# Will this change to a Trainium2 kernel pass its check?

The kernel runs 3 model parts in a row (nomic, lumina, bloom560) on the 8 cores of one Trainium2 chip. It is written with Tile and Bass and kept as a source tree under src/, which a build step joins into one file. The check builds it, runs it in the instruction-level simulator with the race detector on, and compares the outputs with a reference. The source before the change passes.

## The change

~~~diff
--- a/src/nomic/out_proj.py
+++ b/src/nomic/out_proj.py
@@ -44,15 +44,15 @@
         mark.wait(pe)
         turned = core.pe.by(transposes(core, [(ps[k % 2][:, k // 2, at:at + rows], t[f"n_xhat_{name}"][0:rows, 128 * k:128 * (k + 1)]) for k in range(KD)]))
     turned.wait(v)
+    marks = []
     for k in range(KD):
         out, gain, bias = t["n_x1T"][:, 0, k, :], core.params.col("n_g_a", k), core.params.col("n_b_a", k)
         if k % 2:
-            a = core.on_act(out, ps[1][:, k // 2, :], "Identity", (turned,), scale=gain, bias=bias)
+            marks.append(core.on_act(out, ps[1][:, k // 2, :], "Identity", (turned,), scale=gain, bias=bias))
         else:
-            d = core.dve.by(v.tensor_scalar(out, ps[0][:, k // 2, :], gain, bias, core.alu.mult, core.alu.add))
-    banks[0].give(d)
-    banks[1].give(a)
-    return a, d
+            marks.append(core.dve.by(v.tensor_scalar(out, ps[0][:, k // 2, :], gain, bias, core.alu.mult, core.alu.add)))
+        banks[k % 2].give(marks[-1])
+    return marks
 def natural(core):
     t, v = core.t, core.nc.vector
     core.stream.need(v, "n_rows")
@@ -63,5 +63,5 @@
     return mark
 def send(core, exchange, marks):
     t = core.t
-    return exchange.post("n_x1T", lambda r: [(r ^ 1, t["n_x1T"][:, 1, :, :], t["n_x1T"][:, 0, :, :])], marks)
+    return exchange.post("n_x1T", lambda r: [(r ^ 1, t["n_x1T"][:, 1, :, :], t["n_x1T"][:, 0, :, :])], marks[-2:])
 
~~~

## Review

The diff rewrites the end of a function in src/nomic/out_proj.py so that banks[k % 2].give runs once per k instead of once per bank, and the function now returns a list. This look reads the whole file: what are banks, ps and KD, and which callers does the file itself show?

~~~text
$ cat -n src/nomic/out_proj.py | sed -n '1,67p'
1	from src.common.banks import half_words
2	from src.common.mm import accumulate, transposes
3	from src.common.norms import rstd, stats
4	from src.nomic.config import BLOCK, D, EPS, KD, MAIN, REST
5	HALF = D // 2
6	ROWS = ((REST, MAIN, "rest"), (MAIN, 0, "main"))
7	def project(core, arrived):
8	    t, pe, c = core.t, core.nc.tensor, core.c
9	    core.stream.need(pe, "n_wo", "n_x_own")
10	    tiles = []
11	    for n, (rows, at, name) in enumerate(ROWS):
12	        for j in range(2):
13	            tiles.append((rows, at, slice(HALF * j, HALF * (j + 1)), name, core.banks.slot[2 * n + j].take(pe)[0:rows, 0:HALF]))
14	    def add(ks, **kw):
15	        for rows, at, cols, _, ps in tiles:
16	            accumulate(core, ps, [(t["n_mixT"][:, k, at:at + rows], t["n_wo"][:, k, cols]) for k in ks], start=False, **kw)
17	            yield core.pe.by(core.last_matmul)
18	    for rows, at, cols, name, ps in tiles:
19	        accumulate(core, ps, [(c["ident"][0:rows, 0:rows], t[f"n_x_{name}"][0:rows, cols])], stop=False)
20	    arrived[0].wait(pe)
21	    list(add((1, 4), stop=False))
22	    for m in arrived[1:]:
23	        m.wait(pe)
24	    marks = list(add((0, 2, 3, 5)))
25	    return [([tiles[2 * n][4], tiles[2 * n + 1][4]], marks[2 * n + 1]) for n in range(2)]
26	def normalize(core, tiles):
27	    t, v, pe = core.t, core.nc.vector, core.nc.tensor
28	    ready = []
29	    for (rows, at, name), (halves, done), mo in zip(ROWS, tiles, t["n_mo"]):
30	        agg = stats(core, mo, rows, halves, [done])
31	        inv = rstd(core, mo, rows, EPS, [agg])
32	        inv.wait(v)
33	        agg.wait(v)
34	        hat = t[f"n_xhat_{name}"]
35	        for j in range(2):
36	            mark = core.dve.by(v.tensor_scalar(hat[0:rows, HALF * j:HALF * (j + 1)], halves[j], mo.mean(rows), mo.inv(rows),
37	                                               core.alu.subtract, core.alu.mult))
38	        for j in range(2):
39	            core.banks.slot[(2 if name == "main" else 0) + j].give(mark)
40	        ready.append(mark)
41	    banks = core.banks.slot[4], core.banks.slot[5]
42	    ps = [half_words(b.take(pe))[:, 0:KD // 2 * BLOCK].rearrange("p (k c) -> p k c", c=BLOCK) for b in banks]
43	    for (rows, at, name), mark in zip(ROWS, ready):
44	        mark.wait(pe)
45	        turned = core.pe.by(transposes(core, [(ps[k % 2][:, k // 2, at:at + rows], t[f"n_xhat_{name}"][0:rows, 128 * k:128 * (k + 1)]) for k in range(KD)]))
46	    turned.wait(v)
47	    for k in range(KD):
48	        out, gain, bias = t["n_x1T"][:, 0, k, :], core.params.col("n_g_a", k), core.params.col("n_b_a", k)
49	        if k % 2:
50	            a = core.on_act(out, ps[1][:, k // 2, :], "Identity", (turned,), scale=gain, bias=bias)
51	        else:
52	            d = core.dve.by(v.tensor_scalar(out, ps[0][:, k // 2, :], gain, bias, core.alu.mult, core.alu.add))
53	    banks[0].give(d)
54	    banks[1].give(a)
55	    return a, d
56	def natural(core):
57	    t, v = core.t, core.nc.vector
58	    core.stream.need(v, "n_rows")
59	    for rows, at, name in ROWS:
60	        hat, x1 = t[f"n_xhat_{name}"], t[f"n_x1_{name}"]
61	        core.dve.by(v.tensor_mul(x1[0:rows, :], hat[0:rows, :], t["n_rows"][0:rows, 0, :])).wait(v)
62	        mark = core.dve.by(v.tensor_add(x1[0:rows, :], x1[0:rows, :], t["n_rows"][0:rows, 1, :]))
63	    return mark
64	def send(core, exchange, marks):
65	    t = core.t
66	    return exchange.post("n_x1T", lambda r: [(r ^ 1, t["n_x1T"][:, 1, :, :], t["n_x1T"][:, 0, :, :])], marks)
~~~

Banks are core.banks.slot[4] and slot[5], and the file shows no caller; KD comes from src/nomic/config.py. Hazards to settle: repeated give on one bank, the longer list reaching whoever takes the return value of normalize, and marks[-2:] if send is given something else. Who calls normalize, send and the other functions of out_proj, and what is KD?

~~~text
$ grep -rnE 'out_proj|normalize\(|\bsend\(|def give|def take|^ *KD\b|, KD\b.*=|KD =|n_x1T|def half_words' src
src/bloom/config.py:2:KD = D // 128
src/bloom/flow.py:14:    b_cache.out_projection(core, [core.pe.mark()])
src/bloom/cache.py:39:def out_projection(core, after):
src/common/arena.py:21:    def take(self, name, shape, dtype, life=None):
src/common/banks.py:22:def half_words(view):
src/common/sems.py:23:    def take(self, *engs):
src/common/sems.py:28:    def give(self, *marks):
src/nomic/config.py:2:KD = D // 128
src/nomic/flow.py:16:from src.nomic import out_proj as n_out
src/nomic/flow.py:71:    arrived = n_att.send(core, exchange, att.scaled)
src/nomic/flow.py:80:    marks = n_out.normalize(core, tiles)
src/nomic/flow.py:81:    came = n_out.send(core, exchange, marks)
src/nomic/flow.py:92:    y_main = n_fin.normalize(core, 0, MAIN, "main", *main)
src/nomic/flow.py:94:    xn = l_hand.normalize(core, y_main)
src/nomic/flow.py:99:    y_rest = n_fin.normalize(core, 1, REST, "rest", *rest)
src/nomic/flow.py:108:    l_in.out_projection(core, core.kt_ready)
src/nomic/plan.py:29:    a.take("n_x1T", [128, 2, KD, BLOCK], BF16, (N_OUT, N_FFN))
src/nomic/finish.py:4:def normalize(core, n, rows, name, halves, done):
src/nomic/attention.py:17:def send(core, exchange, scaled):
src/nomic/ffn.py:19:    parts = [(marks, [t["n_x1T"][:, s, k, :] for k in range(KD)], BLOCK) for s, marks in enumerate((ready, (came,)))]
src/nomic/ffn.py:22:    rhs = [t["n_x1T"][:, :, k, :] for k in range(KD)]
src/nomic/out_proj.py:26:def normalize(core, tiles):
src/nomic/out_proj.py:48:        out, gain, bias = t["n_x1T"][:, 0, k, :], core.params.col("n_g_a", k), core.params.col("n_b_a", k)
src/nomic/out_proj.py:64:def send(core, exchange, marks):
src/nomic/out_proj.py:66:    return exchange.post("n_x1T", lambda r: [(r ^ 1, t["n_x1T"][:, 1, :, :], t["n_x1T"][:, 0, :, :])], marks)
src/lumina/handover.py:5:def normalize(core, y_ready):
src/lumina/config.py:2:KD, KX = D // 128, D // 256
src/lumina/flow.py:10:from src.lumina import out_proj as l_out
src/lumina/flow.py:41:    arrived = l_att.send(core, exchange, att.scaled)
src/lumina/flow.py:44:    marks = l_out.normalize(core, x2)
src/lumina/inputs.py:26:def out_projection(core, after):
src/lumina/attention.py:15:def send(core, exchange, scaled):
src/lumina/out_proj.py:26:        done = core.pe.by(accumulate(core, ps, [(t["l_mixT"][:, k, :], t["l_wo"][:, k, cols]) for k in range(8, KD)], start=False))
src/lumina/out_proj.py:32:def normalize(core, ready):
~~~

src/nomic/flow.py line 80 takes marks from normalize and line 81 hands them to send; src/nomic/ffn.py line 19 reads n_x1T with a tuple of ready marks. This look reads flow.py around those lines: where else does marks go, and what runs on the engines between?

~~~text
$ cat -n src/nomic/flow.py | sed -n '56,112p'
56	    rope.flush()
57	    for kt in tiles:
58	        n_qkv.value(core, vring, kt)
59	    core.dve.mark().wait(pe)
60	    padded.wait(pe)
61	    core.pin_table()
62	    came.left.wait(v)
63	    n_in.ffn(core, [*core.now(), came.left])
64	    l_in.modulation(core)
65	    att = n_att.bound(core)
66	    att.begin((0, 1), [lambda: l_prep.spread(core)])
67	    att.open()
68	    core.act.mark().wait(pe)
69	    att.run()
70	    core.banks.unwide(att.wide)
71	    arrived = n_att.send(core, exchange, att.scaled)
72	    core.warm(core.banks.slot[7], 6)
73	    core.params.turn(core.banks.slot[4])
74	    core.params.ready.wait(act)
75	    scond = l_mod.condition(core)
76	    core.pin_table()
77	    l_prep.turn(core, core.banks.ring(5, 6), core.dve.mark())
78	    tiles = n_out.project(core, arrived)
79	    l_mod.matvec(core, range(5), scond)
80	    marks = n_out.normalize(core, tiles)
81	    came = n_out.send(core, exchange, marks)
82	    mod_came = l_mod.share(core, exchange, l_mod.matvec(core, range(5, 9), scond))
83	    x1 = n_out.natural(core)
84	    fold = l_fold.Fold(core, mod_came)
85	    hid = n_ffn.hidden(core, marks, came, fold.between)
86	    b_cache.load_keys(core, [core.pe.mark()])
87	    main_came, rest_came = n_ffn.sibling(core, exchange, hid)
88	    core.pin_table()
89	    x1.wait(pe)
90	    main, rest = n_ffn.own(core, main_came, rest_came)
91	    fed = core.pe.mark()
92	    y_main = n_fin.normalize(core, 0, MAIN, "main", *main)
93	    l_fold.gate_rows(core, 0)
94	    xn = l_hand.normalize(core, y_main)
95	    l_fold.biases(core).wait(act)
96	    own = l_hand.turn(core, core.banks.slot[4], xn)
97	    near, far = l_hand.share(core, exchange, own)
98	    l_fold.gate_rows(core, 1)
99	    y_rest = n_fin.normalize(core, 1, REST, "rest", *rest)
100	    lefts = [main_came.left, rest_came.left, *(m.left for m in arrived)]
101	    core.l_padded = l_att.surround(core, exchange, [*core.now(), *lefts])
102	    y_came = n_fin.gather(core, exchange, [y_main, y_rest, far])
103	    core.l_units = l_ffn.Units(core)
104	    banks = core.banks.ring(0, 1, 2, 3)
105	    core.kt_ready = [b_cache.turn(core, banks, two) for two in range(8)][-2:]
106	    core.stream.hold(far)
107	    core.l_units.load(7, [fed, *lefts])
108	    l_in.out_projection(core, core.kt_ready)
109	    core.l_units.load(2, [*core.kt_ready, *lefts])
110	    return (own, *near), far, y_came
~~~

The same grep pointed to src/nomic/ffn.py lines 19 and 22 as the readers of n_x1T in matmul inputs. This look reads that file: how is ready used, once as a whole, or entry by entry against the KD slices?

~~~text
$ cat -n src/nomic/ffn.py | sed -n '1,60p'
1	from src.common.glu import copy_out, first_tiles, tile
2	from src.common.mm import accumulate
3	from src.common.sems import Ring, Slot
4	from src.nomic.config import BLOCK, D, FT, KD, MAIN, REST, UNIT
5	HALF = D // 2
6	OWN, SIB, RESTS = slice(0, MAIN), slice(MAIN, 2 * MAIN), slice(2 * MAIN, UNIT)
7	def _tile(core, m):
8	    t, dests = core.t, []
9	    for first, n, at in ((0, MAIN, 0), (MAIN, REST, 2 * MAIN)):
10	        cols = t["n_hidT"][:, m, at:at + 2 * n].rearrange("p (i j) -> p i j", j=n)
11	        dests.append((cols, lambda view, a=first, n=n: view.rearrange("p (i j) -> p i j", j=BLOCK)[:, :, a:a + n]))
12	    cols = slice(128 * m, 128 * (m + 1))
13	    return [[t[name][:, k, cols] for k in range(KD)] for name in ("n_wg", "n_wu")], dests
14	def hidden(core, ready, came, between):
15	    t, pe = core.t, core.nc.tensor
16	    core.stream.need(pe, "n_wg", "n_wu")
17	    core.glu_banks = core.banks.ring(4, 5, 6, 7)
18	    silu = Ring(Slot(t["n_silu"][:, i, :]) for i in range(2))
19	    parts = [(marks, [t["n_x1T"][:, s, k, :] for k in range(KD)], BLOCK) for s, marks in enumerate((ready, (came,)))]
20	    (w0, d0), (w1, d1) = _tile(core, 0), _tile(core, 1)
21	    mark = first_tiles(core, [w0, w1], parts, silu, [d0, d1])
22	    rhs = [t["n_x1T"][:, :, k, :] for k in range(KD)]
23	    for m in range(2, FT):
24	        (gate, up), dests = _tile(core, m)
25	        mark = tile(core, gate, up, rhs, UNIT, silu, dests)
26	        between(m)
27	    return mark
28	def _down(core, which, rows, first, close):
29	    t, pe, out = core.t, core.nc.tensor, []
30	    for j in range(2):
31	        cols = slice(HALF * j, HALF * (j + 1))
32	        ps = core.banks.slot[first + j].take(pe)[0:rows, 0:HALF]
33	        accumulate(core, ps, [(t["n_hidT"][:, k, which], t["n_wd"][:, k, cols]) for k in range(FT)], stop=close)
34	        out.append((ps, core.pe.by(core.last_matmul)))
35	    return out
36	def sibling(core, exchange, ready):
37	    t = core.t
38	    core.stream.need(core.nc.tensor, "n_wd")
39	    ready.wait(core.nc.tensor)
40	    marks = []
41	    for j, (ps, done) in enumerate(_down(core, SIB, MAIN, 0, True)):
42	        marks.append(copy_out(core, j, t["n_part_main"][:, HALF * j:HALF * (j + 1)], ps, done))
43	        core.banks.slot[j].give(marks[-1])
44	    main = exchange.post("n_rs_main", lambda r: [(r ^ 1, t["n_rs_main"][:, :], t["n_part_main"][:, :])], marks)
45	    marks = []
46	    core.n_rests = _down(core, RESTS, 2 * REST, 2, True)
47	    for j, (ps, done) in enumerate(core.n_rests):
48	        marks.append(copy_out(core, j, t["n_part_rest"][REST:2 * REST, HALF * j:HALF * (j + 1)], ps[REST:2 * REST, :], done))
49	    rest = exchange.post("n_rs_rest", lambda r: [(r ^ 1, t["n_rs_rest"][:, :], t["n_part_rest"][REST:2 * REST, :])], marks)
50	    return main, rest
51	def own(core, main_came, rest_came):
52	    t, pe, c = core.t, core.nc.tensor, core.c
53	    mains = _down(core, OWN, MAIN, 0, False)
54	    out = []
55	    for rows, halves, came, name in ((MAIN, mains, main_came, "main"), (REST, core.n_rests, rest_came, "rest")):
56	        came.wait(pe)
57	        for j, (ps, _) in enumerate(halves):
58	            cols = slice(HALF * j, HALF * (j + 1))
59	            ident = c["ident"][0:rows, 0:rows]
60	            pairs = [(ident, t[f"n_x1_{name}"][0:rows, cols]), (ident, t[f"n_rs_{name}"][0:rows, cols])]
~~~

Besides send, marks goes to n_ffn.hidden at flow.py line 85; ffn.py line 19 puts the whole list beside KD slices, and line 21 passes parts to first_tiles, imported from src/common/glu.py. Does first_tiles pair the marks with the slices, or wait for each of them first, and what takes the banks there?

~~~text
$ cat -n src/common/glu.py | sed -n '1,60p'
1	from src.common.mm import accumulate
2	def tile(core, gate, up, rhs, width, silu, dests, between=lambda: None):
3	    pe = core.nc.tensor
4	    banks, done = [core.glu_banks.next(), core.glu_banks.next()], []
5	    for bank, weights in zip(banks, (gate, up)):
6	        ps = bank.take(pe)[:, 0:width]
7	        shaped = ps if len(rhs[0].shape) == 2 else ps.rearrange("p (a b) -> p a b", b=rhs[0].shape[-1])
8	        pairs = list(zip(weights, rhs))
9	        half = len(pairs) // 2
10	        accumulate(core, shaped, pairs[:half], stop=False)
11	        between()
12	        done.append(core.pe.by(accumulate(core, shaped, pairs[half:], start=False)))
13	        between()
14	    return _activate(core, banks, done, width, silu, dests)
15	def _activate(core, banks, done, width, silu, dests):
16	    v, s = core.nc.vector, silu.next()
17	    s.take(core.nc.scalar)
18	    act = core.on_act(s.view[:, 0:width], banks[0].view[:, 0:width], "Silu", (done[0],))
19	    banks[0].give(act)
20	    done[1].wait(v)
21	    act.wait(v)
22	    for out, pick in dests:
23	        mark = core.dve.by(v.tensor_mul(out, pick(s.view[:, 0:width]), pick(banks[1].view[:, 0:width])))
24	    banks[1].give(mark)
25	    s.give(mark)
26	    return mark
27	def first_tiles(core, weights, parts, silu, dests):
28	    pe = core.nc.tensor
29	    banks, at = [[core.glu_banks.next(), core.glu_banks.next()] for _ in weights], 0
30	    for marks, rhs, width in parts:
31	        early = marks if len(marks) == len(rhs) else ()
32	        for m in marks[len(early):]:
33	            m.wait(pe)
34	        done = []
35	        for pair, slots in zip(weights, banks):
36	            for lhsT, bank in zip(pair, slots):
37	                ps = (bank.view if at else bank.take(pe))[:, at:at + width]
38	                for k, operands in enumerate(zip(lhsT, rhs)):
39	                    if early:
40	                        early[k].wait(pe)
41	                    inst = accumulate(core, ps, [operands], start=k == 0, stop=k == len(rhs) - 1)
42	                done.append(core.pe.by(inst))
43	        at += width
44	    return [_activate(core, banks[i], done[2 * i:2 * i + 2], at, silu, dests[i]) for i in range(len(weights))][-1]
45	def two_halves(core, bank, rows, lhsT, weights, out):
46	    pe, v = core.nc.tensor, core.nc.vector
47	    ps = bank.take(pe)
48	    halves = [(ps[32 * j:32 * j + rows, :], weights(slice(512 * j, 512 * (j + 1)))) for j in range(2)]
49	    for k, a in enumerate(lhsT):
50	        for half, w in halves:
51	            accumulate(core, half, [(a, w[k])], start=k == 0, stop=k == len(lhsT) - 1)
52	    core.pe.by(core.last_matmul).wait(v)
53	    for j, (half, _) in enumerate(halves):
54	        mark = core.dve.by(v.tensor_copy(out[:, 512 * j:512 * (j + 1)], half))
55	    bank.give(mark)
56	    return mark
57	def copy_out(core, on_act, out, ps, done):
58	    if on_act:
59	        return core.on_act(out, ps, "Copy", (done,))
60	    done.wait(core.nc.vector)
~~~

glu.py line 31 turns a list as long as rhs into per-slice waits: with KD marks, line 40 waits early[k] before slice k instead of every mark at line 33. So the hazards are order of marks, slot.give repeated, and waits on older counts. src/common/sems.py lines 23 and 28 define take and give: does give replace, append or refuse?

~~~text
$ cat -n src/common/sems.py | sed -n '1,60p'
1	class Mark:
2	    def __init__(self, count, n):
3	        self.count, self.n = count, n
4	    def wait(self, eng):
5	        self.count.wait(eng, self.n)
6	class Count:
7	    def __init__(self, tc, name):
8	        self.sem, self.n, self.passed = tc.alloc_semaphore(name), 0, {}
9	    def by(self, inst, step=1):
10	        inst.then_inc(self.sem, step)
11	        self.n += step
12	        return Mark(self, self.n)
13	    def mark(self):
14	        return Mark(self, self.n)
15	    def wait(self, eng, n):
16	        key = str(eng.engine)
17	        if n > self.passed.get(key, 0):
18	            eng.wait_ge(self.sem, n)
19	            self.passed[key] = n
20	class Slot:
21	    def __init__(self, view):
22	        self.view, self.owed = view, []
23	    def take(self, *engs):
24	        for mark in self.owed:
25	            for eng in engs:
26	                mark.wait(eng)
27	        return self.view
28	    def give(self, *marks):
29	        self.owed = list(marks)
30	class Ring:
31	    def __init__(self, slots):
32	        self.slots, self.turn = list(slots), 0
33	    def next(self):
34	        slot = self.slots[self.turn % len(self.slots)]
35	        self.turn += 1
36	        return slot
~~~

sems.py line 29 makes give replace the owed marks, so the last give on each bank decides, and lines 17 to 19 wait with wait_ge and skip counts already passed. Still open: whether on_act marks come from one count in order, what ring(4, 5, 6, 7) shares with slot[4] and slot[5], and who else uses these between. Where do the definitions and bank uses lie?

~~~text
$ grep -rnE 'def on_act|def ring|def post|def pin_table|Count\(|first_tiles\(|banks\.slot\[|banks\.ring\(|wait_ge|\.passed|sem_clear|def matvec' src
src/common/core.py:11:        self.pe, self.act, self.dve = Count(tc, "pe"), Count(tc, "act"), Count(tc, "dve")
src/common/core.py:14:        self.pool = Count(tc, "pool")
src/common/core.py:23:            self.counts[name] = Count(self.tc, name)
src/common/core.py:36:    def pin_table(self):
src/common/core.py:40:    def on_act(self, out, in_, func="Copy", after=(), **kw):
src/common/banks.py:9:    def ring(self, *numbers):
src/common/stream.py:5:        self.counts = [Count(tc, f"{name}{i}") for i in range(ring)]
src/common/exchange.py:38:            pool.wait_ge(m.count.sem, m.n)
src/common/exchange.py:63:            pool.wait_ge(m.count.sem, m.n)
src/common/exchange.py:68:    def post(self, name, moves, after=(), near_only=False):
src/common/exchange.py:84:                pool.wait_ge(left.sem, left.n)
src/common/sems.py:8:        self.sem, self.n, self.passed = tc.alloc_semaphore(name), 0, {}
src/common/sems.py:17:        if n > self.passed.get(key, 0):
src/common/sems.py:18:            eng.wait_ge(self.sem, n)
src/common/sems.py:19:            self.passed[key] = n
src/common/glu.py:27:def first_tiles(core, weights, parts, silu, dests):
src/nomic/flow.py:36:    core.warm(core.banks.slot[4], 8)
src/nomic/flow.py:38:    turn = core.banks.ring(6, 7)
src/nomic/flow.py:46:    rope = Rope(core, core.t["n_rope_at"], UNIT, "halves", core.banks.ring(0, 1), core.banks.ring(2, 3))
src/nomic/flow.py:49:    vring, tiles = core.banks.ring(4, 5), iter(range(10))
src/nomic/flow.py:72:    core.warm(core.banks.slot[7], 6)
src/nomic/flow.py:73:    core.params.turn(core.banks.slot[4])
src/nomic/flow.py:77:    l_prep.turn(core, core.banks.ring(5, 6), core.dve.mark())
src/nomic/flow.py:96:    own = l_hand.turn(core, core.banks.slot[4], xn)
src/nomic/flow.py:104:    banks = core.banks.ring(0, 1, 2, 3)
src/nomic/finish.py:14:        core.banks.slot[2 * n + j].give(mark)
src/nomic/attention.py:15:    att.bind(t["n_KT"], t["n_QT"], t["n_KA"], t["n_QA"], t["n_V"], dest, core.banks.wide(0, 2), core.banks.ring(4, 5, 6), core.banks.slot[7])
src/nomic/ffn.py:17:    core.glu_banks = core.banks.ring(4, 5, 6, 7)
src/nomic/ffn.py:21:    mark = first_tiles(core, [w0, w1], parts, silu, [d0, d1])
src/nomic/ffn.py:32:        ps = core.banks.slot[first + j].take(pe)[0:rows, 0:HALF]
src/nomic/ffn.py:43:        core.banks.slot[j].give(marks[-1])
src/nomic/out_proj.py:13:            tiles.append((rows, at, slice(HALF * j, HALF * (j + 1)), name, core.banks.slot[2 * n + j].take(pe)[0:rows, 0:HALF]))
src/nomic/out_proj.py:39:            core.banks.slot[(2 if name == "main" else 0) + j].give(mark)
src/nomic/out_proj.py:41:    banks = core.banks.slot[4], core.banks.slot[5]
src/nomic/prep.py:29:        core.warm(core.banks.slot[4], 2)
src/lumina/flow.py:17:    rope = Rope(core, core.t["l_rope_at"], UNIT, "pairs", core.banks.ring(0, 1), core.banks.ring(2, 3), core.banks.ring(4, 5))
src/lumina/flow.py:18:    vring = core.banks.ring(6, 7)
src/lumina/flow.py:30:    core.warm(core.banks.slot[1], 4)
src/lumina/mod.py:5:def matvec(core, tiles, ready):
src/lumina/mod.py:9:    ps = core.banks.slot[6].take(pe)
(51 lines in all)
~~~

The mod matvec takes slot[6] at src/lumina/mod.py line 9, not the two banks; src/common/core.py lines 11 and 40 hold the counts and on_act. Shared slots in ring, and the order of on_act counts, are still open. Does on_act give marks of one rising act count, and does it wait for turned before the read?

~~~text
$ cat -n src/common/core.py | sed -n '1,60p'
1	from concourse import mybir
2	from src.common.arena import Arena
3	from src.common.banks import Banks
4	from src.common.sems import Count
5	from src.common.stream import Stream
6	F32, BF16 = mybir.dt.float32, mybir.dt.bfloat16
7	class Core:
8	    def __init__(self, tc, ins):
9	        nc = self.nc = tc.nc
10	        self.tc, self.ins = tc, {name: tensor[:] for name, tensor in ins.items()}
11	        self.pe, self.act, self.dve = Count(tc, "pe"), Count(tc, "act"), Count(tc, "dve")
12	        self.arena = Arena(nc)
13	        self.banks = Banks(nc)
14	        self.pool = Count(tc, "pool")
15	        landed = {}
16	        self.stream, self.front = Stream(tc, nc.sync, "stream", 12, landed), Stream(tc, nc.scalar, "front", 12, landed)
17	        self.t, self.dram, self.counts, self.alu = {}, {}, {}, mybir.AluOpType
18	    def place(self, name, shape, dtype, offset, life):
19	        self.t[name] = self.arena.place(name, shape, dtype, offset, life)
20	        return self.t[name]
21	    def count(self, name):
22	        if name not in self.counts:
23	            self.counts[name] = Count(self.tc, name)
24	        return self.counts[name]
25	    def now(self):
26	        return [c.mark() for c in (self.pe, self.act, self.dve)]
27	    def mark_all(self, *engs):
28	        for m in self.now():
29	            for eng in engs:
30	                m.wait(eng)
31	    def warm(self, bank, n, columns=512):
32	        ps = bank.take(self.nc.tensor)
33	        self.zeros_ready.wait(self.nc.tensor)
34	        for _ in range(n):
35	            self.nc.tensor.matmul(ps[:, 0:columns], lhsT=self.t["zeros"][:, 0:128], rhs=self.t["zeros"][:, 0:columns], start=True, stop=True)
36	    def pin_table(self):
37	        self.nc.scalar.preload_act_table_set("natural_log_exp_and_others")
38	    def on_pool(self, inst):
39	        return self.pool.by(inst)
40	    def on_act(self, out, in_, func="Copy", after=(), **kw):
41	        for m in after:
42	            m.wait(self.nc.scalar)
43	        return self.act.by(self.nc.scalar.activation(out, in_, getattr(mybir.ActivationFunctionType, func), **kw))
~~~

on_act waits for turned and raises the act count, so the last two marks cover the earlier ones if each engine completes in order. send now gives marks[-2:] where it gave a and d. exchange.py line 68 defines post; does post depend on the order of after or on its length, and what do came and its left mark stand for?

~~~text
$ cat -n src/common/exchange.py | sed -n '30,96p'
30	        for moves, masks in zip(self.moves, self.masks):
31	            for (to, _, _), mask in zip(moves, masks):
32	                self.came[to] += _ones([mask])
33	    def _even(self):
34	        return len(set(self.came) - {0}) == 1 and len(set(self.own) - {0}) == 1
35	    def emit(self, pool, arm):
36	        r = rank_of(arm)
37	        for m in self.after:
38	            pool.wait_ge(m.count.sem, m.n)
39	        batch = []
40	        for (to, dst, src), mask in sorted(zip(self.moves[r], self.masks[r]), key=lambda m: die(m[0][0]) == die(r)):
41	            pa = address(arm, to)
42	            to_core = dict(rid=pa.rid, pnc=pa.pnc, write_sem=self.count.sem)
43	            if len(self.moves[r]) > 1:
44	                batch.append(bass.RemoteDMATransfer(dma_engine_mask=mask, srcs=[src], dsts=[bass.Dst(dst, **to_core)]))
45	                continue
46	            engines = [e for e in range(16) if mask >> e & 1]
47	            for i, e in enumerate(engines):
48	                pieces = [(s, [bass.Dst(d, **to_core)]) for s, d in _pieces(dst, src, i, len(engines))]
49	                batch.append(bass.RemoteDMATransfer(dma_engine_mask=1 << e, pieces=pieces))
50	        if batch:
51	            pool.remote_dma_fused(batch, local_sem=self.left.sem)
52	        else:
53	            pool.sem_inc(self.left.sem, max(self.own))
54	        if not self.came[r]:
55	            pool.sem_inc(self.count.sem, max(self.came))
56	class Chore:
57	    def __init__(self, count, build, after):
58	        self.count, self.build, self.after = count, build, after
59	        count.n += 1
60	        self.mark = Mark(count, count.n)
61	    def emit(self, pool, arm):
62	        for m in self.after:
63	            pool.wait_ge(m.count.sem, m.n)
64	        self.build(pool).then_inc(self.count.sem, 1)
65	class Exchange:
66	    def __init__(self, core):
67	        self.core, self.items = core, []
68	    def post(self, name, moves, after=(), near_only=False):
69	        p = Post(self.core.count(name), self.core.count(name + "_left"), moves, list(after), near_only)
70	        self.items.append(p)
71	        p.mark.own = p.after
72	        return p.mark
73	    def chore(self, build, after=()):
74	        c = Chore(self.core.pool, build, list(after))
75	        self.items.append(c)
76	        return c.mark
77	    def emit(self):
78	        pool = self.core.nc.gpsimd
79	        counts = {id(p.left): p.left for p in self.items if isinstance(p, Post)}
80	        for arm in pool.switch_core_id(n=256):
81	            for item in self.items:
82	                item.emit(pool, arm)
83	            for left in counts.values():
84	                pool.wait_ge(left.sem, left.n)
85	def parts_to_all(parts, rows):
86	    return lambda r: [(r ^ s, parts[rows * s:rows * (s + 1), :], parts[0:rows, :]) for s in range(1, RANKS)]
~~~

Each arm waits for every mark in after, in any order and number; but line 71 stores after as own on the returned mark, and after now holds the DVE mark first where the old tuple held the ACT mark first. Whether left matters is open. Who reads own, left or after, and by position?

~~~text
$ grep -rnE '\.own\b|\.left\b|\.after\b|class .*Mark|class Post|Slot\(|\.owed' src
src/bloom/qkv.py:8:    for m in (came, *came.own):
src/bloom/out.py:11:    for m in (came, *came.own):
src/bloom/out.py:52:    for m in (came, *came.own):
src/common/banks.py:8:        self.slot = [Slot(self.all[:, BANK * b:BANK * (b + 1)]) for b in range(8)]
src/common/banks.py:12:        ring = Ring([Slot(self.pair(b)) for b in firsts])
src/common/banks.py:14:            slot.give(*self.slot[b].owed, *self.slot[b + 1].owed)
src/common/banks.py:18:            self.slot[b].give(*slot.owed)
src/common/banks.py:19:            self.slot[b + 1].give(*slot.owed)
src/common/rope.py:14:        self.raw = Ring(Slot(region.take(f"rope_raw{i}", [128, width], BF16)) for i in range(3))
src/common/rope.py:15:        self.part = Ring(Slot(region.take(f"rope_part{i}", [128, 2, width], BF16)) for i in range(2))
src/common/rope.py:18:            self.square = Ring(Slot(region.take(f"rope_sq{i}", [128, width], BF16)) for i in range(2))
src/common/rope.py:19:            self.inv = Ring(Slot((region.take(f"rope_ln{i}", [128, width], F32), region.take(f"rope_inv{i}", [128, width], BF16))) for i in range(2))
src/common/attention.py:24:        self.probs = Ring(Slot(region.take(f"att_p{i}", [128, unit], BF16)) for i in range(7))
src/common/attention.py:25:        self.sums = Slot(sums_region.take("att_sums", [64, unit], F32))
src/common/attention.py:28:            self.kept = Slot(sums_region.take("att_kept", [128, unit], F32))
src/common/attention.py:159:            self.kept, self.copied = Slot(self.product.view[:, 0:self.unit]), self.multiplied
src/common/exchange.py:14:class Post:
src/common/exchange.py:16:        self.count, self.left, self.after, self.near_only = count, left, after, near_only
src/common/exchange.py:21:            assert self._even(), (self.came, self.own)
src/common/exchange.py:23:        left.n += max(self.own)
src/common/exchange.py:25:        self.mark.left = Mark(left, left.n)
src/common/exchange.py:28:        self.own = [_ones(masks) for masks in self.masks]
src/common/exchange.py:34:        return len(set(self.came) - {0}) == 1 and len(set(self.own) - {0}) == 1
src/common/exchange.py:37:        for m in self.after:
src/common/exchange.py:51:            pool.remote_dma_fused(batch, local_sem=self.left.sem)
src/common/exchange.py:53:            pool.sem_inc(self.left.sem, max(self.own))
src/common/exchange.py:58:        self.count, self.build, self.after = count, build, after
src/common/exchange.py:62:        for m in self.after:
src/common/exchange.py:71:        p.mark.own = p.after
src/common/exchange.py:79:        counts = {id(p.left): p.left for p in self.items if isinstance(p, Post)}
src/common/sems.py:1:class Mark:
src/common/sems.py:22:        self.view, self.owed = view, []
src/common/sems.py:24:        for mark in self.owed:
src/common/sems.py:29:        self.owed = list(marks)
src/nomic/flow.py:62:    came.left.wait(v)
src/nomic/flow.py:63:    n_in.ffn(core, [*core.now(), came.left])
src/nomic/flow.py:90:    main, rest = n_ffn.own(core, main_came, rest_came)
src/nomic/flow.py:100:    lefts = [main_came.left, rest_came.left, *(m.left for m in arrived)]
src/nomic/ffn.py:18:    silu = Ring(Slot(t["n_silu"][:, i, :]) for i in range(2))
src/build.py:67:        self.own = bound(n for n in self.tree.body if n not in self.drop)
(53 lines in all)
~~~

Of the lines printed, those that read own from a posted mark are in the bloom files, in loops over all its marks, so order inside own is harmless there; left is a count of its own. Open is whether ring(4, 5, 6, 7) hands out the same Slot objects that give updates. banks.py lines 8 and 9 define them: does ring share slot, and do pairs copy owed?

~~~text
$ cat -n src/common/banks.py | sed -n '1,26p'
1	from concourse import mybir
2	from src.common.sems import Ring, Slot
3	F32, BF16 = mybir.dt.float32, mybir.dt.bfloat16
4	BANK = 512
5	class Banks:
6	    def __init__(self, nc):
7	        self.all = nc.alloc_psum_tensor("psum_all", [128, 8 * BANK], F32)
8	        self.slot = [Slot(self.all[:, BANK * b:BANK * (b + 1)]) for b in range(8)]
9	    def ring(self, *numbers):
10	        return Ring([self.slot[b] for b in numbers])
11	    def wide(self, *firsts):
12	        ring = Ring([Slot(self.pair(b)) for b in firsts])
13	        for slot, b in zip(ring.slots, firsts):
14	            slot.give(*self.slot[b].owed, *self.slot[b + 1].owed)
15	        return ring
16	    def unwide(self, ring):
17	        for slot, b in zip(ring.slots, (0, 2)):
18	            self.slot[b].give(*slot.owed)
19	            self.slot[b + 1].give(*slot.owed)
20	    def pair(self, b):
21	        return self.all[:, BANK * b:BANK * (b + 2)].rearrange("p (b c) -> p b c", b=2)
22	def half_words(view):
23	    return view.bitcast(BF16)
~~~

With the waits now inside each open accumulation at glu.py line 40, the accumulate helper and the tensor engine's handling between slices matter. out_proj.py line 2 and glu.py line 1 import it from src/common/mm.py. Does accumulate set start and stop only from its arguments, so that a wait in between leaves the group intact?

~~~text
$ cat -n src/common/mm.py | sed -n '1,40p'
1	def accumulate(core, out, pairs, start=True, stop=True, **kw):
2	    last = len(pairs) - 1
3	    for i, (lhsT, rhs) in enumerate(pairs):
4	        inst = core.nc.tensor.matmul(out, lhsT=lhsT, rhs=rhs, start=start and i == 0, stop=stop and i == last, **kw)
5	    core.last_matmul = inst
6	    return inst
7	def transposes(core, moves):
8	    ident = core.c["ident"]
9	    for out, in_ in moves:
10	        rows = in_.shape[0]
11	        inst = core.nc.tensor.transpose(out, in_, ident[0:rows, 0:rows])
12	    return inst
~~~

banks.py line 10 shows that ring hands out the shared Slot objects, and mm.py lines 1 to 6 show that start and stop come from the arguments alone, so a wait between slices leaves the group intact. The bank, order, exchange and coverage hazards are closed by lines read; the literal value of KD was not printed. Does the check on the changed kernel agree?

## Verdict

1. The change makes normalize return KD marks in k order, DVE for even k and ACT for odd k, and gives the bank mark after each one. send receives the whole list and passes its last two marks to exchange.post.
2. Before, ffn.py line 19 passed two marks, so glu.py lines 32-33 waited for both. Now the length equals that of rhs, so line 40 waits early[k] before slice k. Mark k belongs to the instruction that writes n_x1T[:, 0, k, :], and ffn.py line 19 lists the same k order. The (came,) part has length one and keeps line 33.
3. Banks: sems.py line 29 replaces owed, so the last DVE and ACT marks guard slots 4 and 5, as before. banks.py line 10 shares these slots, and glu.py line 37 takes them. matvec takes slot 6.
4. Counts rise per engine (core.py lines 11 and 43) and waits are wait_ge (sems.py lines 17-19), so an already passed smaller count is safe.
5. send: consecutive k give one DVE and one ACT mark, each the last of its engine, so the half n_x1T[:, 0] that send reads is complete. exchange.py lines 37-38 wait for each; the order is free.
6. Deadlock weighs most: PE waits inside an open accumulation. The awaited evictions wait for turned (out_proj.py lines 45-46, core.py lines 41-42), which precedes them on PE. mm.py line 4 leaves start and stop unaffected. No cycle follows, so the kernel likely passes.

Forecast: passes.

## The check

~~~text
tile_stack_nomic_lumina_bloom560.py: 50 modules, 2266 lines
Relative error of output 0 in the simulator: 4.426e-03
Relative error of output 1 in the simulator: 5.041e-03
Relative error of output 2 in the simulator: 6.368e-03
1 passed
~~~

## What the pass rests on

The check passed on all three outputs, which leaves open why. The candidate is the wait on early[k] at glu.py line 40: the take of slot 4 waits for the last DVE mark, not for the ACT slices. src/lumina/mod.py, whose matvec runs on flow.py line 82 before hidden, may make PE wait for ACT anyway. Does it?

~~~text
$ cat -n src/lumina/mod.py | sed -n '1,50p'
1	from src.common.mm import accumulate
2	from src.lumina.config import KD, MODS
3	def condition(core):
4	    return core.on_act(core.t["l_scond"][:, :], core.params.col("l_cond", 0, KD), "Silu", (core.params.ready,))
5	def matvec(core, tiles, ready):
6	    t, pe = core.t, core.nc.tensor
7	    core.stream.need(pe, "l_wmod")
8	    ready.wait(pe)
9	    ps = core.banks.slot[6].take(pe)
10	    for m in tiles:
11	        inst = accumulate(core, ps[:, m:m + 1], [(t["l_wmod"][:, k, 128 * m:128 * (m + 1)], t["l_scond"][:, k:k + 1]) for k in range(KD)])
12	    return core.pe.by(inst)
13	def share(core, exchange, done):
14	    t, v = core.t, core.nc.vector
15	    done.wait(v)
16	    mark = core.dve.by(v.tensor_add(t["l_modc"][:, :], core.banks.slot[6].view[:, 0:MODS], core.params.col("l_b_mod", 0, MODS)))
17	    core.banks.slot[6].give(mark)
18	    def moves(r):
19	        return [(to, t["l_modT"][:, r, :], t["l_modc"][:, :]) for to in range(8)]
20	    return exchange.post("l_mod", moves, [mark])
21	def vectors(core, came):
22	    t, v = core.t, core.nc.vector
23	    came.wait(v)
24	    flat = t["l_modT"][:, :, :].rearrange("p r m -> p (r m)")
25	    for i, j in enumerate((1, 4)):
26	        core.dve.by(v.tensor_scalar_add(t["l_plus"][:, i, :], flat[:, KD * j:KD * (j + 1)], 1.0))
27	    return core.dve.by(v.tensor_copy(t["l_modb"][:, :], flat))
~~~

Flow.py line 84 builds l_fold.Fold after normalize and before hidden, and its constructor might issue a PE wait of its own. The line of flow.py that imports l_fold was not printed. What does the fold source define, and where does it wait on the tensor engine?

~~~text
$ grep -rnE 'class Fold|l_fold|def between|def __init__\(self, core, mod|\.wait\(pe\)|\.wait\(core\.nc\.tensor\)' src/lumina
src/lumina/handover.py:16:    ready.wait(pe)
src/lumina/flow.py:16:        m.wait(pe)
src/lumina/flow.py:21:            far.wait(pe)
src/lumina/flow.py:31:    core.dve.mark().wait(pe)
src/lumina/flow.py:32:    core.l_padded.wait(pe)
src/lumina/flow.py:38:    core.act.mark().wait(pe)
src/lumina/flow.py:56:    joined.wait(pe)
src/lumina/flow.py:63:    hid.wait(pe)
src/lumina/plan.py:25:    Region(core, P_WORK, S, (N_FFN, N_FFN)).take("l_fold", [128, 2, 3 * 64 * HEADS], F32)
src/lumina/mod.py:8:    ready.wait(pe)
src/lumina/fold.py:5:class Fold:
src/lumina/fold.py:9:        self.ring = Ring(Slot(core.t["l_fold"][:, i, :]) for i in range(2))
src/lumina/fold.py:10:    def between(self, m):
src/lumina/fold.py:31:    core.mod_ready.wait(pe)
src/lumina/finish.py:10:    came.wait(pe)
src/lumina/ffn.py:63:    ready.wait(pe)
src/lumina/out_proj.py:11:    core.wo_ready.wait(pe)
src/lumina/out_proj.py:19:            m.wait(pe)
src/lumina/out_proj.py:22:    arrived[2].wait(pe)
src/lumina/out_proj.py:43:        core.dve.by(v.tensor_scalar(t["l_xn2"][:, cols], t["l_x2"][:, cols], mo.mean(128), mo.inv(128), core.alu.subtract, core.alu.mult)).wait(pe)
src/lumina/prep.py:14:    ready.wait(pe)
~~~

matvec waits for scond, an earlier ACT count, and share involves DVE; mod.py thus brings PE no later ACT mark, beyond the bank that slot[6] owes. The grep put Fold at src/lumina/fold.py line 5. Does its constructor at flow.py line 84 wait on PE for an ACT mark before hidden starts?

~~~text
$ cat -n src/lumina/fold.py | sed -n '1,35p'
1	from src.common.mm import accumulate
2	from src.common.sems import Ring, Slot
3	from src.lumina import mod
4	from src.lumina.config import KD, KX
5	class Fold:
6	    FIRST = 3
7	    def __init__(self, core, came):
8	        self.core, self.came = core, came
9	        self.ring = Ring(Slot(core.t["l_fold"][:, i, :]) for i in range(2))
10	    def between(self, m):
11	        core = self.core
12	        if m == self.FIRST:
13	            core.mod_ready = mod.vectors(core, self.came)
14	            for eng in (core.nc.scalar, core.nc.vector):
15	                core.stream.need(eng, "l_wraw")
16	        if 0 < m - self.FIRST <= KX:
17	            self._weights(m - self.FIRST - 1)
18	    def _weights(self, k):
19	        core, t, v = self.core, self.core.t, self.core.nc.vector
20	        raw, plus = t["l_wraw"], t["l_plus"]
21	        tmp = self.ring.next()
22	        tmp.take(core.nc.scalar)
23	        mark = core.on_act(tmp.view, raw[:, KX + k, :], "Copy", (core.mod_ready,), scale=plus[:, 0, KX + k:KX + k + 1])
24	        mark.wait(v)
25	        mark = core.dve.by(v.scalar_tensor_tensor(t["l_wf"][:, k, :], raw[:, k, :], plus[:, 0, k:k + 1], tmp.view, core.alu.mult, core.alu.add))
26	        tmp.give(mark)
27	def biases(core):
28	    t, pe, v = core.t, core.nc.tensor, core.nc.vector
29	    raw, mod0 = t["l_wraw"], t["l_modb"]
30	    core.stream.need(pe, "l_wraw")
31	    core.mod_ready.wait(pe)
32	    bank = core.banks.slot[6]
33	    ps = bank.take(pe)
34	    for m in range(3):
35	        accumulate(core, ps[:, m:m + 1], [(raw[:, k, 128 * m:128 * (m + 1)], mod0[:, k:k + 1]) for k in range(KD)])
~~~

core.py line 5 imports Stream from src/common/stream.py, and ffn.py line 16 calls need on PE just before first_tiles. Could need make PE wait for something that follows the ACT evictions and so hide a missing ACT wait?

~~~text
$ cat -n src/common/stream.py | sed -n '1,50p'
1	from src.common.sems import Count
2	class Stream:
3	    def __init__(self, tc, eng, name, ring, landed):
4	        self.eng, self.issued, self.landed = eng, 0, landed
5	        self.counts = [Count(tc, f"{name}{i}") for i in range(ring)]
6	    def load(self, name, out, in_, after=()):
7	        count = self.counts[self.issued % len(self.counts)]
8	        self.issued += 1
9	        count.wait(self.eng, count.n)
10	        for m in after:
11	            m.wait(self.eng)
12	        mark = count.by(self.eng.dma_start(out=out, in_=in_), 16)
13	        self.landed.setdefault(name, []).append(mark)
14	        return mark
15	    def hold(self, *marks):
16	        for m in marks:
17	            m.wait(self.eng)
18	    def need(self, eng, *names):
19	        for name in names:
20	            for m in self.landed[name]:
21	                m.wait(eng)
~~~

stream.py lines 18-21 make need wait for loads by name, and fold.py lines 7-9 issue no PE wait, so neither line shows an ACT order for PE before first_tiles. This patch keeps the list length and the DVE marks but hands the neighbouring DVE mark for every odd slice. Does the check then report a race on n_x1T?

The safety rests on early[k].wait(pe) at glu.py line 40 for odd k: those n_x1T slices are written by ACT (out_proj.py, on_act branch), and the take of slot 4 waits for the last DVE mark, not for an ACT one. With a DVE mark in their place, the first gate matmuls on slices 1, 3 and 5 should read on PE with no order after the ACT writes. The second matmul group takes slot 5, which owes the last ACT mark, so it likely stays ordered. The failure should be a data race in the first group.

~~~diff
--- a/src/nomic/ffn.py
+++ b/src/nomic/ffn.py
@@ -16,6 +16,7 @@
     core.stream.need(pe, "n_wg", "n_wu")
     core.glu_banks = core.banks.ring(4, 5, 6, 7)
     silu = Ring(Slot(t["n_silu"][:, i, :]) for i in range(2))
+    ready = [ready[k - k % 2] for k in range(KD)]
     parts = [(marks, [t["n_x1T"][:, s, k, :] for k in range(KD)], BLOCK) for s, marks in enumerate((ready, (came,)))]
     (w0, d0), (w1, d1) = _tile(core, 0), _tile(core, 1)
     mark = first_tiles(core, [w0, w1], parts, silu, [d0, d1])
~~~

Data race: the race detector reports PE reading n_x1T, in the matmul of glu.py line 41, against the ACT activation of core.py line 43 that writes an odd slice. The build succeeds.

~~~text
tile_stack_nomic_lumina_bloom560.py: 50 modules, 2267 lines
E   concourse.bass_interp.WorkerRaceCondition: Worker process crashed during simulation: 1 (exit code 1), 2 (exit code 1), 3 (exit code 1), 4 (exit code 1), 5 (exit code 1), 6 (exit code 1), 7 (exit code 1), 8 (exit code 1)
E   Worker 1 raised bass_rust.RaceCondition: Single-core race (core 0)
E   READ(timed_kernel/n_x1T_117) without proper synchronization with prior op WRITE(timed_kernel/n_x1T_117) which is Activation instruction #117, but this READ is only synchronized with Activation instructions through #116.
E   Prior Instruction I-1638 : ACT Activation wait:S[pe]>=209 out=[dt.bfloat16@timed_kernel/n_x1T_117_set+160:[[1920, 128], [1, 160]]] in=[dt.bfloat16@psum_all_set+5120:[[8192, 128], [1, 160]], dt.float32@timed_kernel/param_cols_264_set+7:[[128, 128], [1, 1]], dt.float32@timed_kernel/param_cols_264_set+1:[[128, 128], [1, 1]], 0] func=ActivationFunctionType.Identity  update:S[act]++1 layer=timed_kernel
E   Current Instruction I-1705 :  PE Matmult out=[dt.float32@psum_all_set+2048:[[4096, 128], [1, 160]]] in=[dt.bfloat16@timed_kernel/n_x1T_117_set+160:[[1920, 128], [1, 160]], dt.bfloat16@timed_kernel/n_wg_98_set+1536:[[9216, 128], [1, 128]]] start_tensor_calc=False stop_tensor_calc=False tile_size=(128, 128) tile_position=(0, 0)  layer=timed_kernel
E   Prior WRITE AP: PhysicalAccessPattern(ap=[[1920, 128], [1, 160]], offset=160, dtype=dt.bfloat16, dynamic_ap_info=None, memref='timed_kernel/n_x1T_117', memsetref='timed_kernel/n_x1T_117_set', shape_register=None, bass_ap=None)
E   Current READ AP: PhysicalAccessPattern(ap=[[1920, 128], [1, 160]], offset=160, dtype=dt.bfloat16, dynamic_ap_info=None, memref='timed_kernel/n_x1T_117', memsetref='timed_kernel/n_x1T_117_set', shape_register=None, bass_ap=None)
E   Shadow view of prior WRITE:864
E   Shadow view of current READ:864
E   Prior Instruction Traceback:
E     File "test_sim_stack_nomic_lumina_bloom560.py", line 1161, in test_tile_stack_nomic_lumina_bloom560
E       _rtest()
E     File "test_sim_stack_nomic_lumina_bloom560.py", line 867, in test_tile_stack_nomic_lumina_bloom560
E       _ret = tile_stack_nomic_lumina_bloom560_kernel(tc, ins, outs)
E     File "src/main.py:8, in tile_stack_nomic_lumina_bloom560_kernel
E       schedule__run(tc, ins, outs)
E     File "src/schedule.py:40, in schedule__run
E       lumina_flow__layer(core, exchange, *nomic_flow__layer(core, exchange))
E     File "src/nomic/flow.py:80, in nomic_flow__layer
E       marks = nomic_out_proj__normalize(core, tiles)
E     File "src/nomic/out_proj.py:51, in nomic_out_proj__normalize
E       marks.append(core.on_act(out, ps[1][:, k // 2, :], "Identity", (turned,), scale=gain, bias=bias))
E     File "src/common/core.py:43, in on_act
E       return self.act.by(self.nc.scalar.activation(out, in_, getattr(common_core__mybir.ActivationFunctionType, func), **kw))
E   Current Instruction Traceback:
E     File "test_sim_stack_nomic_lumina_bloom560.py", line 1161, in test_tile_stack_nomic_lumina_bloom560
E       _rtest()
E     File "test_sim_stack_nomic_lumina_bloom560.py", line 867, in test_tile_stack_nomic_lumina_bloom560
E       _ret = tile_stack_nomic_lumina_bloom560_kernel(tc, ins, outs)
E     File "src/main.py:8, in tile_stack_nomic_lumina_bloom560_kernel
E       schedule__run(tc, ins, outs)
E     File "src/schedule.py:40, in schedule__run
E       lumina_flow__layer(core, exchange, *nomic_flow__layer(core, exchange))
E     File "src/nomic/flow.py:85, in nomic_flow__layer
E       hid = nomic_ffn__hidden(core, marks, came, fold.between)
E     File "src/nomic/ffn.py:22, in nomic_ffn__hidden
E       mark = common_glu__first_tiles(core, [w0, w1], parts, silu, [d0, d1])
E     File "src/common/glu.py:41, in common_glu__first_tiles
E       inst = common_mm__accumulate(core, ps, [operands], start=k == 0, stop=k == len(rhs) - 1)
E     File "src/common/mm.py:4, in common_mm__accumulate
E       inst = core.nc.tensor.matmul(out, lhsT=lhsT, rhs=rhs, start=start and i == 0, stop=stop and i == last, **kw)
E   caused by RuntimeError: in instruction I-1705: OpDebugInfo(OpDebugInfoData { op_name: None, tensorizer_id: None, filename: Some("tile_stack_nomic_lumina_bloom560.py"), lineno: Some(326), bass_funcname: Some("common_mm__accumulate"), kernel_name: Some("test_tile_stack_nomic_lumina_bloom560:timed_kernel"), 
E   (The other workers' errors are in this exception's `raised`, and on stderr.)
1 failed
~~~

## Why

With the change, normalize returns one mark per slice of n_x1T[:, 0], so the list is as long as rhs in first_tiles, and src/common/glu.py line 40 calls early[k].wait(pe) before the matmul on slice k. The take of slot 4 already waits for the last DVE mark; the odd slices are written by ACT. When ffn.py passed the neighbouring DVE mark for odd k, worker 1 raised RaceCondition: PE matmul I-1705 read slice 1, written by ACT instruction #117, while synchronized with ACT only through #116. That run does not isolate the repeated give or marks[-2:] in send.

PE's reads of the ACT-written slices held where a wait on an ACT mark covering the write came first, in the old code and the new, and the read of slice 1 failed where DVE marks replaced the ACT marks.

Read before the verdict: src/nomic/out_proj.py:1-67, src/nomic/flow.py:56-112, src/nomic/ffn.py:1-60, src/common/glu.py:1-60, src/common/sems.py:1-60, src/common/core.py:1-60, src/common/exchange.py:30-96, src/common/banks.py:1-26, src/common/mm.py:1-40.
